# Will this change to a Trainium2 kernel pass its check?

The kernel runs 3 model parts in a row (swinl, vae, smol135) on the 8 cores of one Trainium2 chip. It is written with Tile and Bass and kept as a source tree under src/, which a build step joins into one file. The check builds it, runs it in the instruction-level simulator with the race detector on, and compares the outputs with a reference. The source before the change passes.

## The change

~~~diff
--- a/src/common/consts.py
+++ b/src/common/consts.py
@@ -1,48 +1,55 @@
 from src.common.dt import ALU, BF
-from src.common.stream import issue, landed
-VECTORS = [
-    ("swinl_g_a", 6), ("swinl_b_a", 6), ("swinl_b_q", 3), ("swinl_b_k", 3), ("swinl_g_m", 6), ("swinl_b_m", 6),
-    ("swinl_b_up", 24), ("vae_g_r1", 4), ("vae_b_r1", 4), ("vae_b_c1c", 4), ("vae_time", 4), ("vae_g_r2", 4),
-    ("vae_b_r2", 4), ("vae_b_c2c", 4), ("vae_g_at", 4), ("vae_b_at", 4), ("vae_b_q", 4), ("vae_b_k", 4), ("vae_b_v", 4),
-    ("smol135_g_a", 5), ("smol135_g_m", 5),
+from src.common.stream import landed, ring
+EARLY = [("swinl_g_a", 6), ("swinl_b_a", 6), ("swinl_b_q", 3), ("swinl_b_k", 3)]
+LATE = [
+    ("swinl_g_m", 6), ("swinl_b_m", 6), ("swinl_b_up", 24), ("vae_g_r1", 4), ("vae_b_r1", 4), ("vae_b_c1c", 4), ("vae_time", 4),
+    ("vae_g_r2", 4), ("vae_b_r2", 4), ("vae_b_c2c", 4), ("vae_g_at", 4), ("vae_b_at", 4), ("vae_b_q", 4), ("vae_b_v", 4),
+    ("smol135_g_a", 5), ("smol135_g_m", 5), ("smol135_cos", 1), ("smol135_sin", 1),
 ]
-LOADS = len(VECTORS) + 2
-ROWS = sum(n for _, n in VECTORS)
-LANDED = (14, 16 * LOADS)
-ROW_OF, at = {}, 0
-for name_, n_ in VECTORS:
-    ROW_OF[name_], at = at, at + n_
+L_EARLY = (14, 16 * len(EARLY))
+L_LATE = (14, L_EARLY[1] + 16 * (len(LATE) + 2))
+ROWS = [sum(n for _, n in part) for part in (EARLY, LATE)]
+COLUMN, at_ = {}, 0
+for name_, n_ in EARLY + LATE:
+    COLUMN[name_], at_ = at_, at_ + n_
 def vec(k, name, i=0, n=1):
-    return k.t["vecs"][:, ROW_OF[name] + i : ROW_OF[name] + i + n]
+    return k.t["vecs"][:, COLUMN[name] + i : COLUMN[name] + i + n]
+def loads(k, part):
+    tag, rows, out, row = (L_EARLY, L_LATE)[part], k.t[f"vecrows{part}"], [], 0
+    wait = [(ring(k, L_EARLY[0]), L_EARLY[1])] if part else []
+    for name, n in (EARLY, LATE)[part]:
+        src = k.ins[name]
+        flat = src[:, :].rearrange("o c -> (o c)") if len(src.shape) == 2 else src[:]
+        size = flat.shape[0]
+        if size == 32:
+            out.append((tag, rows[row : row + 1, :].rearrange("o (q c) -> o q c", q=4), flat.rearrange("(o q c) -> o q c", o=1, q=1).to_broadcast([1, 4, 32])))
+        else:
+            full = size // 128
+            out.append((tag, rows[row : row + full, :], flat[: 128 * full].rearrange("(r c) -> r c", c=128), *wait))
+            if full < n:
+                out.append((tag, rows[row + full : row + n, : size - 128 * full], flat[128 * full :].rearrange("(r c) -> r c", r=1)))
+        row, wait = row + n, []
+    return out
 def make(k):
     t, pool, done = k.t, k.pool, k.sem("consts")
-    loads = []
-    for name, n in VECTORS:
-        flat = k.ins[name][:, :].rearrange("o c -> (o c)") if name == "vae_time" else k.ins[name][:]
-        full, row = flat.shape[0] // 128, ROW_OF[name]
-        loads.append((LANDED, t["vecrows"][row : row + full, :], flat[: 128 * full].rearrange("(r c) -> r c", c=128)))
-        if full < n:
-            rest = flat.shape[0] - 128 * full
-            loads.append((LANDED, t["vecrows"][row + full : row + n, :rest], flat[128 * full :].rearrange("(r c) -> r c", r=1)))
-    assert len(loads) == LOADS
-    k.dve.memset(t["vecrows"], 0.0).then_inc(k.sem("consts.clear"), 1)
-    k.act.wait_ge(k.sem("consts.clear"), 1)
-    issue(k, loads, k.act)
     steps = k.sem("consts.steps")
-    pool.memset(t["mhalf"], -0.5).then_inc(done, 1)
     pool.memset(t["ident"], 0.0).then_inc(steps, 1)
     pool.memset(t["flip"], 0.0).then_inc(steps, 1)
     pool.memset(t["ones"], 1.0)
+    pool.memset(t["mhalf"], -0.5).then_inc(done, 1)
     pool.wait_ge(steps, 1)
     pool.affine_select(t["ident"], t["ident"], [[-1, 128]], ALU.not_equal, 1.0, base=0, channel_multiplier=1).then_inc(done, 1)
     pool.wait_ge(steps, 2)
     flip = t["flip"].rearrange("p (j u) -> p j u", j=4)
     pool.affine_select(flip, flip, [[-32, 4], [1, 32]], ALU.not_equal, 1.0, base=-31, channel_multiplier=1).then_inc(done, 1)
-def transpose_vectors(k, bank):
+def clear(k):
+    k.dve.memset(k.t["vecrows1"], 0.0).then_inc(k.sem("consts.clear"), 1)
+def turn(k, part, bank):
+    rows, first = ROWS[part], part * ROWS[0]
     k.pe.wait_ge(k.sem("consts"), 2)
-    k.pe.wait_ge(*landed(k, LANDED))
-    out = k.bank16[bank][:, :ROWS]
-    k.pe.transpose(out, k.t["vecrows"][:ROWS, :], k.t["ident"][:ROWS, :ROWS]).then_inc(k.sem("vecs"), 1)
-    k.dve.wait_ge(k.sem("vecs"), 1)
-    k.dve.tensor_copy(k.t["vecs"][:, :ROWS], out).then_inc(k.sem("vecs"), 1)
+    k.pe.wait_ge(*landed(k, (L_EARLY, L_LATE)[part]))
+    out = k.bank16[bank][:, :rows]
+    k.pe.transpose(out, k.t[f"vecrows{part}"][:rows, :], k.t["ident"][:rows, :rows]).then_inc(k.sem("vecs"), 1)
+    k.dve.wait_ge(k.sem("vecs"), 2 * part + 1)
+    k.dve.tensor_copy(k.t["vecs"][:, first : first + rows], out).then_inc(k.sem("vecs"), 1)
 
--- a/src/schedule.py
+++ b/src/schedule.py
@@ -10,27 +10,32 @@
 from src.vae import attend, conv, hand, query, vout
 from src.vae import loads as vae_loads
 def load(k):
+    stream.issue(k, [*consts.loads(k, 0), *swinl_loads.value_bias(k)], k.act)
     swinl_loads.inputs(k)
-    stream.issue(k, swinl_loads.rows(k), k.act)
-    stream.issue(k, vae_loads.rows(k), k.act)
-    stream.issue(k, smol_loads.angles(k), k.act)
     stream.issue(k, swinl_loads.attention(k))
     swinl_loads.own_rows(k)
-    stream.issue(k, swinl_loads.mlp(k))
+    consts.clear(k)
+    small = [*consts.loads(k, 1), *swinl_loads.rows(k), *vae_loads.rows(k)]
+    k.sp.wait_ge(k.sem("consts.clear"), 1)
+    for i, one in enumerate(swinl_loads.mlp(k)):
+        stream.issue(k, [one, *small[6 * i : 6 * i + 6]])
     stream.issue(k, vae_loads.all_of(k))
-    stream.issue(k, smol_loads.cache(k))
-    stream.issue(k, smol_loads.weights(k))
+    stream.issue(k, smol_loads.cache(k, "k"))
+    stream.issue(k, smol_loads.attention(k, (k.sem("gn2.in"), 16)))
+    stream.issue(k, smol_loads.cache(k, "v"))
+    stream.issue(k, smol_loads.mlp(k, (k.sem("x2r.in"), 16)))
 def swinl(k):
     consts.make(k)
     qkv.prepare(k)
     hand.prepare(k)
     prep.constants(k)
-    consts.transpose_vectors(k, 7)
+    consts.turn(k, 0, 7)
     ln1.run(k)
     qkv.first(k)
     attn.run(k)
     mixx.send(k, "attn.mixed")
     hand.pads(k)
+    consts.turn(k, 1, 3)
     wo.run(k)
     ln2.run(k)
     up.run(k)
@@ -43,8 +48,8 @@
     hand.exchange_edges(k)
     down.matmuls(k, 0, 1, 8, 24)
     down.evacuate(k, 0, 1)
+    hand.edges(k)
     out.send(k, stage0, 0)
-    hand.edges(k)
     down.matmuls(k, 1, 0, 0, 12)
     conv.first_norm(k)
     down.matmuls(k, 1, 0, 12, 18)
@@ -54,12 +59,12 @@
     down.evacuate(k, 1, 0)
     down.matmuls(k, 1, 1, 0, 24)
     down.evacuate(k, 1, 1)
-    out.send(k, stage0, 1)
     query.turn_weights(k)
     prep.rotation(k)
     for chunk in range(3):
         prep.turn_keys(k, chunk, chunk % 2, (k.sem("kT.dve"), 4))
     conv.second_norm(k)
+    out.send(k, stage0, 1)
     conv.second(k)
     conv.residual(k)
     for chunk in range(3, 9):
--- a/src/smol135/config.py
+++ b/src/smol135/config.py
@@ -9,7 +9,6 @@
 FAR = 2.0 ** 100
 BLOCKS = 66
 L_K, L_V, L_QK, L_WV, L_O, L_GU, L_DN = (6, 64), (7, 48), (8, 80), (9, 48), (10, 48), (11, 80), (12, 32)
-L_ROWS = (15, 192)
 B_X, B_MS, B_QK, B_ROT, B_S = 4, 5, 6, (0, 1), 7
 B_MX, B_MB, B_MIX, B_SUM, B_NEW = 4, 5, 2, 3, 6
 B_MT, B_O, B_MS2, B_GU, B_DN, B_OUT = 0, 1, 4, 5, (6, 7), (2, 3)
--- a/src/smol135/loads.py
+++ b/src/smol135/loads.py
@@ -5,30 +5,24 @@
         (tag, out[:, :4], in_[:512].rearrange("(k p) m -> p k m", p=128), *waits),
         (tag, out[:64, 4], in_[512:]),
     ]
-def cache(k):
-    loads = []
-    for tag, name, old in ((c.L_K, "k", 48), (c.L_V, "v", 32)):
-        past = k.ins[f"smol135_{name}_past"][:, :, :, :].rearrange("b j (p n) e -> p (b j) (n e)", p=128)
-        waits = (ring(k, tag[0]), old), (k.sem("up.pe"), 24)
-        loads.append((tag, k.t[f"smol.{name}c"].rearrange("p q n e -> p q (n e)"), past, *waits))
-    return loads
-def weights(k):
-    t, ins = k.t, k.ins
-    w = lambda name: ins[f"smol135_{name}"][:, :]
-    old = lambda slot: (ring(k, slot), 16)
+def cache(k, name):
+    tag, old = (c.L_K, 48) if name == "k" else (c.L_V, 32)
+    past = k.ins[f"smol135_{name}_past"][:, :, :, :].rearrange("b j (p n) e -> p (b j) (n e)", p=128)
+    out = k.t[f"smol.{name}c"].rearrange("p q n e -> p q (n e)")
+    return [(tag, out, past, (ring(k, tag[0]), old), (k.sem("up.pe"), 24))]
+def attention(k, *waits):
+    t, w, old = k.t, lambda name: k.ins[f"smol135_{name}"][:, :], lambda slot: (ring(k, slot), 16)
     return [
-        *split(c.L_QK, t["smol.w_qk"][:, :, : c.DIM], w("w_q"), old(8), (k.sem("down.pe"), 4)),
+        *split(c.L_QK, t["smol.w_qk"][:, :, : c.DIM], w("w_q"), old(8), (k.sem("down.pe"), 4), *waits),
         *split(c.L_QK, t["smol.w_qk"][:, :, c.DIM :], w("w_k")),
         *split(c.L_WV, t["smol.w_v"], w("w_v"), old(9)),
         *split(c.L_O, t["smol.w_o"], w("w_o"), old(10)),
-        *split(c.L_GU, t["smol.w_gu"][:, :, : 2 * c.HID], w("w_gate"), old(11)),
+    ]
+def mlp(k, *waits):
+    t, w, old = k.t, lambda name: k.ins[f"smol135_{name}"][:, :], lambda slot: (ring(k, slot), 16)
+    return [
+        *split(c.L_GU, t["smol.w_gu"][:, :, : 2 * c.HID], w("w_gate"), old(11), *waits),
         *split(c.L_GU, t["smol.w_gu"][:, :, 2 * c.HID :], w("w_up")),
         (c.L_DN, t["smol.w_dn"][: c.HID], w("w_down").rearrange("(k p) m -> p k m", p=c.HID), old(12)),
     ]
-def angles(k):
-    t, ins = k.t, k.ins
-    return [
-        (c.L_ROWS, t["smol.angle"][32 * q : 32 * q + 32, i : i + 1], ins[f"smol135_{n}"][:, :].rearrange("o c -> c o"))
-        for q in range(4) for i, n in enumerate(("cos", "sin"))
-    ]
 
--- a/src/smol135/plan.py
+++ b/src/smol135/plan.py
@@ -54,7 +54,7 @@
         ("smol.y2", [576], BF, "sffn", "end"),
     ),
     *stack(
-        203680,
+        203936,
         ("smol.onesf", [128], F32, "start", "end"),
         ("smol.maskL", [128], BF, "start", "scores"),
         ("smol.maskR", [18], BF, "start", "scores"),
@@ -62,7 +62,6 @@
         ("smol.sel", [16], F32, "start", "end"),
         ("smol.i2", [64], BF, "start", "sqkv"),
         ("smol.rot", [64], BF, "start", "sqkv"),
-        ("smol.angle", [2], BF, "start", "sqkv"),
         ("smol.sign", [1], F32, "start", "sqkv"),
         ("smol.cosin", [2], F32, "start", "sqkv"),
         ("smol.xo", [5, 2], BF, "start", "sqkv"),
--- a/src/smol135/prep.py
+++ b/src/smol135/prep.py
@@ -1,3 +1,4 @@
+from src.common.consts import vec
 from src.common.dt import ALU
 from src.common.stream import landed
 from src.smol135 import config as c
@@ -37,10 +38,9 @@
     ident, i2, rot, cosin = t["ident"], t["smol.i2"], t["smol.rot"], t["smol.cosin"]
     k.dve.wait_ge(k.sem("consts"), 3)
     k.dve.wait_ge(k.sem("smol.consts"), 7)
-    k.dve.wait_ge(*landed(k, c.L_ROWS))
     k.dve.tensor_tensor(i2, ident[:, :64], ident[:, 64:], ALU.add).then_inc(s, 1)
-    k.dve.tensor_copy(cosin[:, 0:1], t["smol.angle"][:, 0:1]).then_inc(s, 1)
-    k.dve.tensor_tensor(cosin[:, 1:2], t["smol.angle"][:, 1:2], t["smol.sign"], ALU.mult).then_inc(s, 1)
+    k.dve.tensor_copy(cosin[:, 0:1], vec(k, "smol135_cos")).then_inc(s, 1)
+    k.dve.tensor_tensor(cosin[:, 1:2], vec(k, "smol135_sin"), t["smol.sign"], ALU.mult).then_inc(s, 1)
     k.dve.wait_ge(s, 3)
     k.dve.tensor_scalar(rot, i2, cosin[:, 0:1], None, ALU.mult).then_inc(s, 1)
     k.dve.wait_ge(s, 4)
--- a/src/swinl/attn.py
+++ b/src/swinl/attn.py
@@ -14,7 +14,6 @@
     pe_program(k)
     dve_program(k)
     act_program(k)
-    pool_program(k)
 def scores(k, i):
     g, b = divmod(i, c.BLOCKS)
     t, out = k.t, k.bank[c.B_S[i % RING_S]][:, : c.WIN]
@@ -95,6 +94,12 @@
             q = s // 2 - 1
             k.dve.wait_ge(k.sem("attn.exp"), 2 * q + 2)
             k.dve.reciprocal(rin[:, 2 * q : 2 * q + 2], total[:, 2 * q : 2 * q + 2]).then_inc(k.sem("attn.rin"), 1)
+        if s % 2 and 3 <= s <= c.TILES + 1:
+            q = (s - 3) // 2
+            k.dve.wait_ge(k.sem("attn.rin"), q + 1)
+            for i in (2 * q, 2 * q + 1):
+                tile = k.t["swinl.p"][:, i % RING_P]
+                k.dve.tensor_scalar(tile, tile, rin[:, i : i + 1], None, ALU.mult).then_inc(k.sem("attn.scaled"), 1)
         q = (s - LAG - 2) // 2
         if s % 2 == 0 and 0 <= q < PAIRS and q % 5 not in ON_ACT:
             copy(k, q, k.dve)
@@ -132,9 +137,4 @@
 def mix_copy(k, g):
     k.act.wait_ge(k.sem("attn.mix"), g + 1)
     k.act.copy(k.t["swinl.mixT"][:, g], k.bank[c.B_MIX[g % 2]][:, : c.WIN]).then_inc(k.sem("attn.mixed"), 1)
-def pool_program(k):
-    p, rin = k.t["swinl.p"], k.t["swinl.rin"]
-    for i in range(c.TILES):
-        k.pool.wait_ge(k.sem("attn.rin"), i // 2 + 1)
-        k.pool.tensor_scalar(p[:, i % RING_P], p[:, i % RING_P], rin[:, i : i + 1], None, ALU.mult).then_inc(k.sem("attn.scaled"), 1)
 
--- a/src/swinl/config.py
+++ b/src/swinl/config.py
@@ -12,7 +12,7 @@
 L_X = ((0, 16), (1, 16), (2, 16))
 L_Q, L_K, L_V, L_BIAS, L_XR, L_O = (3, 16), (4, 16), (5, 16), (6, 48), (7, 32), (8, 16)
 L_UP, L_DOWN = ((9, 16), (10, 16), (11, 16)), ((12, 16), (13, 16))
-L_ROWS = (15, 192)
+L_BV, L_ROWS = (15, 16), (15, 64)
 B_Q, B_K, B_V = 6, 7, (0, 1, 2)
 B_S, B_PT, B_MIX = (0, 1, 2), (3, 4, 5), (6, 7)
 B_WO = ((0, 1), (2, 3))
--- a/src/swinl/loads.py
+++ b/src/swinl/loads.py
@@ -1,5 +1,6 @@
 from concourse import bass
 from src.common import exchange, stream
+from src.common.stream import landed
 from src.swinl import config as c
 def ktiles(ap):
     return ap.rearrange("(k p) m -> p k m", p=128)
@@ -34,12 +35,12 @@
         *[(c.L_UP[i], t["swinl.w_up"][:, :, 1024 * i : 1024 * (i + 1)], up[:, :, 1024 * i : 1024 * (i + 1)]) for i in range(3)],
         *[(c.L_DOWN[i], t["swinl.w_down"][:, 12 * i : 12 * (i + 1)], down[:, 12 * i : 12 * (i + 1)]) for i in range(2)],
     ]
+def value_bias(k):
+    return [(c.L_BV, k.t["swinl.bv"], k.ins["swinl_b_v"][:].partition_broadcast(128))]
 def rows(k):
-    t, ins = k.t, k.ins
-    row = lambda name: ins[name][:].rearrange("(o c) -> o c", o=1)
+    t, row = k.t, lambda name: k.ins[name][:].rearrange("(o c) -> o c", o=1)
     return [
-        (c.L_ROWS, t["swinl.bv"], ins["swinl_b_v"][:].partition_broadcast(128)),
-        (c.L_ROWS, t["swinl.rows"][0:1, 0], row("swinl_b_o")),
+        (c.L_ROWS, t["swinl.rows"][0:1, 0], row("swinl_b_o"), landed(k, c.L_BV)),
         (c.L_ROWS, t["swinl.rows"][0:1, 1], row("swinl_b_down")),
     ]
 
--- a/src/swinl/plan.py
+++ b/src/swinl/plan.py
@@ -53,7 +53,8 @@
         ("ident", [128], BF, "start", "end"),
         ("flip", [128], BF, "start", "attn"),
         ("ones", [128], BF, "start", "end"),
-        ("vecrows", [128], BF, "start", "start"),
+        ("vecrows0", [128], BF, "start", "start"),
+        ("vecrows1", [128], BF, "start", "wo"),
         ("vecs", [128], F32, "start", "end"),
         ("mhalf", [8], F32, "start", "end"),
         ("vae.row_o", [512], BF, "start", "vout"),
--- a/src/swinl/qkv.py
+++ b/src/swinl/qkv.py
@@ -42,7 +42,7 @@
     out, src = k.t["swinl.kT"][:, g], k.bank[c.B_K][:, : c.WIN]
     k.act.activation(out, src, ACT.Identity, bias=vec(k, "swinl_b_k", g)).then_inc(k.sem("qkv.act"), 1)
 def v_evacuate(k):
-    k.dve.wait_ge(*landed(k, c.L_ROWS))
+    k.dve.wait_ge(*landed(k, c.L_BV))
     for i in range(3):
         k.dve.wait_ge(k.sem("qkv.pe"), 3 + i)
         k.dve.tensor_tensor(k.t["swinl.v"][:, i], k.bank[c.B_V[i]][:, : c.HALF], k.t["swinl.bv"], ALU.add).then_inc(k.sem("qkv.dve"), 1)
--- a/src/vae/config.py
+++ b/src/vae/config.py
@@ -7,7 +7,7 @@
 Q = OWN + SHARED
 EPS, SCALE = 1e-6, 0.044194174
 L_C1, L_K, L_Q, L_C2, L_V, L_O = (0, 32), (1, 32), (2, 32), (3, 32), (4, 32), (5, 32)
-L_ROWS = (15, 192)
+L_ROWS = (15, 64)
 B_HAND, B_GROUP = 0, 1
 B_C1, B_C2 = (2, 3, 4, 5), (0, 1, 6, 7)
 B_KT = (0, 1)
~~~

## Review

The diff moves constant loads, queue order, a scaling loop and tile plans. This look asks which files src holds, so that both sides of each changed wait can be opened.

~~~text
$ wc -l src/*
    1 src/NAME
  206 src/build.py
   30 src/common/arena.py
    5 src/common/banks.py
   47 src/common/consts.py
   13 src/common/ctx.py
    9 src/common/dt.py
   31 src/common/exchange.py
   38 src/common/groupnorm.py
    8 src/common/layout.py
   10 src/common/norms.py
    5 src/common/pe.py
    5 src/common/stages.py
   13 src/common/stream.py
   16 src/main.py
  108 src/schedule.py
   16 src/smol135/config.py
  118 src/smol135/ffn.py
   33 src/smol135/loads.py
   39 src/smol135/mix.py
   71 src/smol135/plan.py
   62 src/smol135/prep.py
   89 src/smol135/qkv.py
   51 src/smol135/scores.py
  139 src/swinl/attn.py
   22 src/swinl/config.py
   29 src/swinl/down.py
   42 src/swinl/ln1.py
   41 src/swinl/ln2.py
   44 src/swinl/loads.py
   31 src/swinl/mixx.py
   13 src/swinl/out.py
   63 src/swinl/plan.py
   67 src/swinl/qkv.py
   23 src/swinl/up.py
   30 src/swinl/wo.py
   64 src/vae/attend.py
   21 src/vae/config.py
   81 src/vae/conv.py
   47 src/vae/hand.py
   20 src/vae/loads.py
   54 src/vae/plan.py
   87 src/vae/query.py
   63 src/vae/vout.py
 2005 total
~~~

The listing shows src/swinl/attn.py at 139 lines, where the diff moves the scaling from Pool to DVE. This look asks which semaphores order scores, scaling, transposes and copies.

~~~text
$ cat -n src/swinl/attn.py | sed -n '1,80p'
1	from src.common.dt import ACT, ALU, AX
2	from src.common.stream import landed
3	from src.swinl import config as c
4	from src.swinl import qkv
5	LAG = 4
6	RING_S, RING_P, RING_T = 3, 6, 3
7	PAIRS = c.TILES // 2
8	ON_ACT = (1, 3)
9	LATER = {2: ("q", 1), 4: ("k", 1), 6: ("q", 2), 8: ("k", 2)}
10	def copies(q, on_act):
11	    mine = [p for p in range(5) if (p in ON_ACT) == on_act]
12	    return len(mine) * (q // 5) + sum(p <= q % 5 for p in mine)
13	def run(k):
14	    pe_program(k)
15	    dve_program(k)
16	    act_program(k)
17	    pool_program(k)
18	def scores(k, i):
19	    g, b = divmod(i, c.BLOCKS)
20	    t, out = k.t, k.bank[c.B_S[i % RING_S]][:, : c.WIN]
21	    if i >= RING_S:
22	        k.pe.wait_ge(k.sem("attn.exp"), i - RING_S + 1)
23	    if b == 0:
24	        k.pe.wait_ge(k.sem("qkv.dve"), (4, 5, 6)[g])
25	        k.pe.wait_ge(k.sem("qkv.act"), (2, 4, 6)[g])
26	    first = 288 - 32 * b
27	    k.pe.matmul(out, t["flip"], t["swinl.bias"][:, g, first : first + c.WIN], start=True, stop=False)
28	    k.pe.matmul(out, t["swinl.qbd"][:, g, b], t["swinl.kT"][:, g], start=False, stop=True).then_inc(k.sem("attn.scores"), 1)
29	def turn(k, q):
30	    bank, p = k.bank16[c.B_PT[q % RING_T]], k.t["swinl.p"]
31	    if q >= RING_T:
32	        k.pe.wait_ge(k.sem("attn.copy_act" if (q - RING_T) % 5 in ON_ACT else "attn.copy_dve"), copies(q - RING_T, (q - RING_T) % 5 in ON_ACT))
33	    for odd in (0, 1):
34	        i = 2 * q + odd
35	        k.pe.wait_ge(k.sem("attn.scaled"), i + 1)
36	        tile = p[:, i % RING_P]
37	        for chunk in (0, 1):
38	            k.pe.transpose(bank[:, 256 * chunk + 128 * odd : 256 * chunk + 128 * (odd + 1)], tile[:, 128 * chunk : 128 * (chunk + 1)], k.t["ident"])
39	        last = k.pe.transpose(bank[64 * odd : 64 * odd + 64, 512:640], tile[:, 256:320], k.t["ident"])
40	    last.then_inc(k.sem("attn.turned"), 1)
41	def mix(k, g):
42	    v, pT, bank = k.t["swinl.v"], k.t["swinl.pT"][:, g % 2], k.bank[c.B_MIX[g % 2]]
43	    k.pe.wait_ge(k.sem("attn.copy_act"), copies(5 * g + 4, True))
44	    k.pe.wait_ge(k.sem("attn.copy_dve"), copies(5 * g + 4, False))
45	    if g == 0:
46	        k.pe.wait_ge(k.sem("qkv.act"), 6)
47	        k.pe.wait_ge(k.sem("qkv.dve"), 6)
48	    if g == 2:
49	        k.pe.wait_ge(k.sem("attn.mixed"), 1)
50	    for step in range(4):
51	        if step == 3:
52	            k.pe.wait_ge(k.sem("attn.half"), g + 1)
53	        for j in range(4):
54	            head = slice(128 * g + 32 * j, 128 * g + 32 * j + 32)
55	            out = bank[32 * j : 32 * j + 32, : c.WIN]
56	            if step in (0, 2):
57	                chunk = step // 2
58	                rhs = pT[:, :, 256 * chunk : 256 * (chunk + 1)].rearrange("p q (o h u) -> p q o h u", o=2, h=4)[:, :, :, j]
59	                lhsT = v[:, chunk, head]
60	                out = out.rearrange("p (q o u) -> p q o u", q=5, o=2)
61	            else:
62	                odd = step // 2
63	                rows = slice(64 * odd, 64 * odd + 64)
64	                rhs = pT[rows, :, 512 + 32 * j : 544 + 32 * j]
65	                lhsT = v[rows, 2, head]
66	                out = out.rearrange("p (q o u) -> p q o u", q=5, o=2)[:, :, odd]
67	            last = k.pe.matmul(out, lhsT, rhs, start=step == 0, stop=step == 3)
68	        if step == 1:
69	            last.then_inc(k.sem("attn.half"), 1)
70	    last.then_inc(k.sem("attn.mix"), 1)
71	def pe_program(k):
72	    k.pe.wait_ge(k.sem("consts"), 3)
73	    k.pe.wait_ge(*landed(k, c.L_BIAS))
74	    for s in range(c.TILES + LAG + 2):
75	        if s in LATER:
76	            kind, g = LATER[s]
77	            (qkv.q_matmuls if kind == "q" else qkv.k_matmuls)(k, g)
78	        if s < c.TILES:
79	            scores(k, s)
80	        if s >= LAG and (s - LAG) % 2 and (s - LAG) // 2 < PAIRS:
~~~

The lines show attn.turn waiting for attn.scaled. The hazards are DVE order in attn, bank 3 for the second transpose, and SP queue blocking. This look asks how attn's DVE loop and ACT loop are ordered.

~~~text
$ cat -n src/swinl/attn.py | sed -n '78,139p'
78	        if s < c.TILES:
79	            scores(k, s)
80	        if s >= LAG and (s - LAG) % 2 and (s - LAG) // 2 < PAIRS:
81	            q = (s - LAG) // 2
82	            turn(k, q)
83	            if q % 5 == 0 and q:
84	                mix(k, q // 5 - 1)
85	    mix(k, 2)
86	def dve_program(k):
87	    nmx, total, rin = k.t["swinl.nmx"], k.t["swinl.sum"], k.t["swinl.rin"]
88	    for s in range(c.TILES + LAG + 4):
89	        if s < c.TILES:
90	            k.dve.wait_ge(k.sem("attn.scores"), s + 1)
91	            k.dve.tensor_reduce(nmx[:, s : s + 1], k.bank[c.B_S[s % RING_S]][:, : c.WIN], AX.X, ALU.max, negate=True).then_inc(k.sem("attn.max"), 1)
92	        if s in LATER and LATER[s][0] == "q":
93	            qkv.q_evacuate(k, LATER[s][1], k.dve, 4 + 2 * LATER[s][1])
94	        if s % 2 == 0 and 2 <= s <= c.TILES:
95	            q = s // 2 - 1
96	            k.dve.wait_ge(k.sem("attn.exp"), 2 * q + 2)
97	            k.dve.reciprocal(rin[:, 2 * q : 2 * q + 2], total[:, 2 * q : 2 * q + 2]).then_inc(k.sem("attn.rin"), 1)
98	        q = (s - LAG - 2) // 2
99	        if s % 2 == 0 and 0 <= q < PAIRS and q % 5 not in ON_ACT:
100	            copy(k, q, k.dve)
101	def copy(k, q, engine):
102	    engine.wait_ge(k.sem("attn.turned"), q + 1)
103	    if q >= 10:
104	        engine.wait_ge(k.sem("attn.mix"), 1)
105	    out, in_ = k.t["swinl.pT"][:, q // 5 % 2, q % 5], k.bank16[c.B_PT[q % RING_T]][:, :640]
106	    if engine is k.act:
107	        k.act.copy(out, in_).then_inc(k.sem("attn.copy_act"), 1)
108	    else:
109	        k.dve.tensor_copy(out, in_).then_inc(k.sem("attn.copy_dve"), 1)
110	def act_program(k):
111	    p, nmx, total = k.t["swinl.p"], k.t["swinl.nmx"], k.t["swinl.sum"]
112	    for s in range(c.TILES + LAG + 4):
113	        if s < c.TILES:
114	            k.act.wait_ge(k.sem("attn.max"), s + 1)
115	            if s >= RING_P:
116	                k.act.wait_ge(k.sem("attn.turned"), (s - RING_P) // 2 + 1)
117	            k.act.activation(
118	                p[:, s % RING_P], k.bank[c.B_S[s % RING_S]][:, : c.WIN], ACT.Exp, bias=nmx[:, s : s + 1], accum_out=total[:, s : s + 1],
119	            ).then_inc(k.sem("attn.exp"), 1)
120	        if s in LATER:
121	            kind, g = LATER[s]
122	            if kind == "q":
123	                qkv.q_evacuate(k, g, k.act, 4 + 2 * g)
124	            else:
125	                qkv.k_evacuate(k, g, 5 + 2 * g)
126	        q = (s - LAG - 2) // 2
127	        if s % 2 == 0 and 0 <= q < PAIRS and q % 5 in ON_ACT:
128	            copy(k, q, k.act)
129	        if s % 2 == 0 and q in (6, 11):
130	            mix_copy(k, q // 5 - 1)
131	    mix_copy(k, 2)
132	def mix_copy(k, g):
133	    k.act.wait_ge(k.sem("attn.mix"), g + 1)
134	    k.act.copy(k.t["swinl.mixT"][:, g], k.bank[c.B_MIX[g % 2]][:, : c.WIN]).then_inc(k.sem("attn.mixed"), 1)
135	def pool_program(k):
136	    p, rin = k.t["swinl.p"], k.t["swinl.rin"]
137	    for i in range(c.TILES):
138	        k.pool.wait_ge(k.sem("attn.rin"), i // 2 + 1)
139	        k.pool.tensor_scalar(p[:, i % RING_P], p[:, i % RING_P], rin[:, i : i + 1], None, ALU.mult).then_inc(k.sem("attn.scaled"), 1)
~~~

In attn.py the DVE scaling at odd step s takes tiles s-3 and s-2 after the reciprocal of step s-1, lines 94-97, while PE turns them at step s+2, lines 80-82; no cycle shows there. The second transpose puts vectors in bank 3. This look asks whether wo's first matmul waits for the DVE copy of bank 3.

~~~text
$ cat -n src/swinl/wo.py | sed -n '1,30p'
1	from src.common import pe
2	from src.common.stream import landed
3	from src.swinl import config as c
4	from src.swinl.mixx import COUNT
5	def run(k):
6	    t, ident = k.t, k.t["ident"]
7	    mixall, w, xr, brow = t["swinl.mixall"], t["swinl.w_o"], t["swinl.xr"], t["swinl.rows"]
8	    def out(part, half):
9	        lo, hi = c.CUTS[half]
10	        return k.bank[c.B_WO[part][half]][: c.PART[part], : hi - lo]
11	    def heads(part, half, g):
12	        lo, hi = c.CUTS[half]
13	        cols = slice(c.COLS[part], c.COLS[part + 1])
14	        return [(mixall[:, 3 * hh + g, cols], w[:, 3 * hh + g, lo:hi]) for hh in (0, 1)]
15	    k.pe.wait_ge(*landed(k, c.L_XR))
16	    k.pe.wait_ge(*landed(k, c.L_ROWS))
17	    k.pe.wait_ge(*landed(k, c.L_O))
18	    k.pe.wait_ge(k.sem("attn.exp"), c.TILES)
19	    k.pe.wait_ge(k.sem("attn.copy_dve"), 9)
20	    for part in (0, 1):
21	        n = c.PART[part]
22	        for half, (lo, hi) in enumerate(c.CUTS):
23	            pe.group(k, out(part, half), [(ident[:n, :n], xr[:n, part, lo:hi]), (t["ones"][0:1, :n], brow[0:1, 0, lo:hi])], stop=False)
24	    for g in range(c.GROUPS):
25	        k.pe.wait_ge(k.sem(f"mixx.in{g}"), COUNT)
26	        for part in (0, 1):
27	            for half in (0, 1):
28	                last = pe.group(k, out(part, half), heads(part, half, g), start=False, stop=g == 2)
29	                if g == 2:
30	                    last.then_inc(k.sem("wo.pe"), 1)
~~~

The changed vecs tile is now filled in two parts. This look asks which lines read vec or wait on the vecs semaphore.

~~~text
$ grep -rnE 'vec\(|sem\("vecs"\)|vae_b_k|import.*consts' src
src/swinl/ln2.py:35:            gain, bias = vec(k, "swinl_g_m", kt), vec(k, "swinl_b_m", kt)
src/swinl/up.py:23:        k.act.activation(hidT[:, m], src, ACT.Gelu_apprx_tanh, bias=vec(k, "swinl_b_up", m)).then_inc(k.sem("up.act"), 1)
src/swinl/qkv.py:38:            last = k.dve.tensor_scalar(out, in_, vec(k, "swinl_b_q", g)[rows], c.SCALE, ALU.add, ALU.mult)
src/swinl/qkv.py:43:    k.act.activation(out, src, ACT.Identity, bias=vec(k, "swinl_b_k", g)).then_inc(k.sem("qkv.act"), 1)
src/swinl/qkv.py:60:    k.dve.tensor_scalar(k.t["swinl.bqs"], vec(k, "swinl_b_q", 0, 3), c.SCALE, None, ALU.mult).then_inc(k.sem("qkv.bqs"), 1)
src/swinl/ln1.py:33:    k.dve.wait_ge(k.sem("vecs"), 2)
src/swinl/ln1.py:35:        src, gain, bias = k.bank16[kt][:, : c.WIN], vec(k, "swinl_g_a", kt), vec(k, "swinl_b_a", kt)
src/swinl/ln1.py:37:            k.act.wait_ge(k.sem("vecs"), 2)
src/vae/vout.py:31:            k.act.activation(mv[:, co], src, ACT.Identity, bias=vec(k, "vae_b_v", co)).then_inc(k.sem("tiles.act"), 1)
src/vae/vout.py:34:            k.dve.tensor_scalar(mv[:, co], src, vec(k, "vae_b_v", co), None, ALU.add).then_inc(k.sem("tiles.dve"), 1)
src/vae/query.py:43:    groupnorm.affine(k, 2, "gn3", stats, vec(k, "vae_g_at", 0, 4), vec(k, "vae_b_at", 0, 4), k.bank[c.B_GROUP3], c.EPS)
src/vae/query.py:65:            k.act.activation(qT[:, co], src, ACT.Identity, bias=vec(k, "vae_b_q", co)).then_inc(on_act, 1)
src/vae/query.py:68:            k.dve.tensor_scalar(qT[:, co], src, vec(k, "vae_b_q", co), None, ALU.add).then_inc(on_dve, 1)
src/vae/conv.py:29:    k.dve.tensor_tensor(t["vae.shift"], vec(k, "vae_b_c1c", 0, 4), vec(k, "vae_time", 0, 4), ALU.add)
src/vae/conv.py:32:    groupnorm.affine(k, 0, "gn1", stats, vec(k, "vae_g_r1", 0, 4), vec(k, "vae_b_r1", 0, 4), k.bank[c.B_GROUP], c.EPS)
src/vae/conv.py:53:    groupnorm.affine(k, 1, "gn2", stats, vec(k, "vae_g_r2", 0, 4), vec(k, "vae_b_r2", 0, 4), k.bank[c.B_GROUP], c.EPS, shift=t["vae.shift"])
src/vae/conv.py:70:            x2[:, co], k.bank[c.B_C2[co]][:, : c.OWN], vec(k, "vae_b_c2c", co), t["vae.xT"][:, co, c.HALO : c.HALO + c.OWN], ALU.add, ALU.add,
src/schedule.py:2:from src.common import consts, exchange, stream
src/common/consts.py:6:    ("vae_b_r2", 4), ("vae_b_c2c", 4), ("vae_g_at", 4), ("vae_b_at", 4), ("vae_b_q", 4), ("vae_b_k", 4), ("vae_b_v", 4),
src/common/consts.py:15:def vec(k, name, i=0, n=1):
src/common/consts.py:45:    k.pe.transpose(out, k.t["vecrows"][:ROWS, :], k.t["ident"][:ROWS, :ROWS]).then_inc(k.sem("vecs"), 1)
src/common/consts.py:46:    k.dve.wait_ge(k.sem("vecs"), 1)
src/common/consts.py:47:    k.dve.tensor_copy(k.t["vecs"][:, :ROWS], out).then_inc(k.sem("vecs"), 1)
src/smol135/ffn.py:38:    gain = vec(k, "smol135_g_m", 0, 5).unsqueeze(2)
src/smol135/qkv.py:28:    gain = vec(k, "smol135_g_a", 0, 5).unsqueeze(2).to_broadcast([128, 5, c.OWN])
~~~

The whole list of vec readers names no vae_b_k reader. wo lines 15-19 wait for XR, ROWS, O, attn.exp and attn.copy_dve 9, with no vecs wait. This look asks what B_WO, PART and CUTS are.

~~~text
$ cat -n src/swinl/config.py | sed -n '1,22p'
1	WIN, DIM, HID = 320, 768, 3072
2	KT = DIM // 128
3	HALF = DIM // 2
4	GROUPS, BLOCKS = 3, 10
5	TILES = GROUPS * BLOCKS
6	SCALE, EPS = 0.176776695, 1e-5
7	PART = (96, 64)
8	COLS = (0, 96, 160)
9	HT = HID // 128
10	ROWS = (128, 128, 64)
11	SPAN = 608
12	L_X = ((0, 16), (1, 16), (2, 16))
13	L_Q, L_K, L_V, L_BIAS, L_XR, L_O = (3, 16), (4, 16), (5, 16), (6, 48), (7, 32), (8, 16)
14	L_UP, L_DOWN = ((9, 16), (10, 16), (11, 16)), ((12, 16), (13, 16))
15	L_ROWS = (15, 192)
16	B_Q, B_K, B_V = 6, 7, (0, 1, 2)
17	B_S, B_PT, B_MIX = (0, 1, 2), (3, 4, 5), (6, 7)
18	B_WO = ((0, 1), (2, 3))
19	B_LN2 = ((4, 5), (6, 7))
20	B_UP = (0, 1, 2, 3)
21	B_DOWN = ((4, 5), (6, 7))
22	CUTS = ((0, 512), (512, 768))
~~~

wo has no vecs wait before its bank writes at lines 20-23. This look asks whether bank and bank16 name the same PSUM bytes.

~~~text
$ grep -rnE '.*' src/common/banks.py
1:from src.common.dt import BF, F32
2:BANKS = 8
3:def place(nc):
4:    wide = [nc.alloc_psum_tensor(f"bank{b}", [128, 512], F32) for b in range(BANKS)]
5:    return [w[:] for w in wide], [w.bitcast(BF)[:] for w in wide]
~~~

B_WO line 18 gives bank 3 to part 1 half 1; bank16 is a bitcast of the same bank. This look asks whether the pe group helper adds a wait of its own before a matmul.

~~~text
$ grep -rnE '.*' src/common/pe.py
1:def group(k, out, pairs, start=True, stop=True):
2:    last = None
3:    for i, (lhsT, rhs) in enumerate(pairs):
4:        last = k.pe.matmul(out, lhsT, rhs, start=start and i == 0, stop=stop and i == len(pairs) - 1)
5:    return last
~~~

pe.group adds no wait. This look asks whether the context adds dependencies of its own to engine instructions.

~~~text
$ grep -rnE '.*' src/common/ctx.py
1:from src.common import arena, banks
2:class Ctx:
3:    def __init__(self, tc, ins, outs):
4:        self.tc, self.nc, self.ins, self.outs = tc, tc.nc, ins, outs
5:        nc = tc.nc
6:        self.pe, self.act, self.dve, self.pool, self.sp = nc.tensor, nc.scalar, nc.vector, nc.gpsimd, nc.sync
7:        self.t = arena.place(nc)
8:        self.bank, self.bank16 = banks.place(nc)
9:        self.named = {}
10:    def sem(self, name):
11:        if name not in self.named:
12:            self.named[name] = self.tc.alloc_semaphore(name.replace(".", "_"), fresh=True)
13:        return self.named[name]
~~~

The race on bank 3 stands unless the framework adds order. This look asks which code sets up engines, waits and loads at the end of src/schedule.py.

~~~text
$ cat -n src/schedule.py | sed -n '73,108p'
73	def smol135(k):
74	    smol_qkv.tokens(k)
75	    smol_qkv.norm(k)
76	    smol_qkv.project(k)
77	    smol_qkv.rotate(k)
78	    scores.matmuls(k)
79	    smol_qkv.values(k)
80	    scores.softmax(k)
81	    mix.matmuls(k)
82	    conv.preload(k, ACT.Silu)
83	    ffn.project(k)
84	    ffn.norm(k)
85	    ffn.hidden(k)
86	    ffn.down(k)
87	    ffn.total(k)
88	def finish(k):
89	    for _, rank in exchange.arms(k.pool):
90	        k.pool.wait_ge(k.sem("sent"), mixx.sent(rank) + 6 * 16 + 4 * 8)
91	    out.arrived(k)
92	    vout.arrived(k)
93	def run(tc, ins, outs):
94	    k = Ctx(tc, ins, outs)
95	    nc = tc.nc
96	    stage0 = nc.dram_tensor("y0_stage", [1280, 768], BF)
97	    stage1 = nc.dram_tensor("y1_stage", [768, 512], BF)
98	    with tc.tile_critical():
99	        load(k)
100	        swinl(k)
101	        vae(k, stage0, stage1)
102	        smol135(k)
103	        finish(k)
104	    for arm in tc.SwitchCoreId([mybir.EngineType.SP], n=128):
105	        if arm.logical % 8 == 0:
106	            nc.sync.dma_start(outs[2][:, :], k.t["smol.y2"][:16])
107	            nc.sync.dma_start(outs[1][:, :], stage1[:, :])
108	            nc.sync.dma_start(outs[0][:, :], stage0[:, :])
~~~

run at schedule.py lines 98-103 places all parts in one tile_critical block and ctx.py line 6 gives bare engines, so between engines only the written waits order bank 3. This look asks whether the SP loads ahead of the late vectors hold a wait that may block.

~~~text
$ cat -n src/swinl/loads.py | sed -n '1,44p'
1	from concourse import bass
2	from src.common import exchange, stream
3	from src.swinl import config as c
4	def ktiles(ap):
5	    return ap.rearrange("(k p) m -> p k m", p=128)
6	def inputs(k):
7	    x, xw = k.ins["swinl_x"], k.t["swinl.xw"]
8	    for _, r in exchange.arms(k.sp):
9	        w0 = c.WIN * (r // 2)
10	        stream.issue(k, [(c.L_X[i], xw[: c.ROWS[i], i], x[w0 + 128 * i : w0 + 128 * i + c.ROWS[i], :]) for i in range(3)])
11	def own_rows(k):
12	    x, xr = k.ins["swinl_x"], k.t["swinl.xr"]
13	    for _, r in exchange.arms(k.sp):
14	        a, b = c.PART
15	        stream.issue(k, [
16	            (c.L_XR, xr[:a, 0], x[a * r : a * r + a, :]),
17	            (c.L_XR, xr[:b, 1], x[768 + b * r : 768 + b * r + b, :]),
18	        ])
19	def attention(k):
20	    t, ins = k.t, k.ins
21	    bias = ins["swinl_pos_bias"]
22	    table = lambda g: bass.AP(bias, 4 * g * 2559 + 960, [[2559, 4], [1, 32], [1, c.SPAN]])
23	    return [
24	        (c.L_Q, t["swinl.w_q"], ktiles(ins["swinl_w_q"][:, :])),
25	        (c.L_K, t["swinl.w_k"], ktiles(ins["swinl_w_k"][:, :])),
26	        (c.L_V, t["swinl.w_v"], ktiles(ins["swinl_w_v"][:, :])),
27	        *[(c.L_BIAS, t["swinl.bias"][:, g], table(g)) for g in range(c.GROUPS)],
28	    ]
29	def mlp(k):
30	    t, ins = k.t, k.ins
31	    up, down = ktiles(ins["swinl_w_up"][:, :]), ktiles(ins["swinl_w_down"][:, :])
32	    return [
33	        (c.L_O, t["swinl.w_o"], ktiles(ins["swinl_w_o"][:, :])),
34	        *[(c.L_UP[i], t["swinl.w_up"][:, :, 1024 * i : 1024 * (i + 1)], up[:, :, 1024 * i : 1024 * (i + 1)]) for i in range(3)],
35	        *[(c.L_DOWN[i], t["swinl.w_down"][:, 12 * i : 12 * (i + 1)], down[:, 12 * i : 12 * (i + 1)]) for i in range(2)],
36	    ]
37	def rows(k):
38	    t, ins = k.t, k.ins
39	    row = lambda name: ins[name][:].rearrange("(o c) -> o c", o=1)
40	    return [
41	        (c.L_ROWS, t["swinl.bv"], ins["swinl_b_v"][:].partition_broadcast(128)),
42	        (c.L_ROWS, t["swinl.rows"][0:1, 0], row("swinl_b_o")),
43	        (c.L_ROWS, t["swinl.rows"][0:1, 1], row("swinl_b_down")),
44	    ]
~~~

No load in mlp (lines 33-36) carries a wait. The bank 3 overlap between turn and wo remains: turn is placed before wo.run, and wo.py lines 15-19 hold no wait for the vecs copy. The question is whether the check reports that overlap.

## Verdict

1. The change splits the constant vectors and adds consts.turn(k, 1, 3) just before wo.run. PE transposes 92 columns into bank16[3] and raises vecs to 3; DVE waits for 3, then copies the bank and raises vecs to 4.
2. Before, one transpose used bank 7 ahead of ln1, where ln1.py lines 33 and 37 wait for vecs 2.
3. banks.py lines 4-5 make bank16[3] a bitcast of bank[3]. B_WO (config.py line 18) gives bank 3 to part 1, half 1: 64 partitions, 256 F32 columns. These bytes include part of the copy's source.
4. wo.py lines 15-19 wait for loads, attn.exp and attn.copy_dve 9. copies(14, False) is 9, reached by the attention copies ahead of the new copy on DVE. Lines 20-23 then write bank 3 before any mixx wait; pe.group adds none. ctx.py line 6 and tile_critical show bare engines. The PE write and the DVE read are unordered: a data race.
5. Attention scaling on DVE waits for attn.rin, and PE turns the pair two steps later; no cycle was found.
6. SP loads ahead of the late vectors carry no blocking wait.
7. Groupnorm and query internals were not opened; likely harmless. Step 4 weighs most.

Forecast: data race.

## The check

~~~text
tile_stack_swinl_vae_smol135.py: 42 modules, 1848 lines
E   concourse.bass_interp.WorkerRaceCondition: Worker process crashed during simulation: 1 (exit code 1), 2 (exit code 1), 3 (exit code 1), 4 (exit code 1), 5 (exit code 1), 6 (exit code 1), 7 (exit code 1), 8 (exit code 1)
E   Worker 1 raised bass_rust.PsumBankConflict: PSUM bank conflict (core 0): PE WRITE(bank3) and the earlier DVE READ(bank3) both use PSUM bank 3, partitions 0-31, and nothing orders them: the earlier instruction is DVE instruction #112 and engine PE is only synchronized with DVE instructions through #111. Two engines may not access one 2048-byte PSUM bank within the same 32-partition quadrant at the same time, reads included and whether or not their bytes overlap (here partitions 0-127 on DVE and 0-63 on PE): the bank is one single-ported RAM per partition and the hardware does not arbitrate. On trn2 the NEFF runs to completion and NRT reports TRAINIUM_NC_ERROR_TYPE_PSUM_COLLISION (NRT_EXEC_COMPLETED_WITH_ERR, code 1004), a colliding read can return corrupted data and a colliding Activation or DVE write is mostly dropped; measured for every pairing of a PE write, an Activation read or write and a DVE read or write in one block, clean across quadrants and across banks. Order the two with a semaphore wait, or put them on different banks. (neuron-cc's scheduler fences such pairs, in a 
E   Prior Instruction I-8314 : DVE TensorCopy wait:S[vecs]>=3 out=[dt.float32@timed_kernel/vecs_134_set+18:[[128, 128], [1, 92]]] in=[dt.bfloat16@bank3_set:[[1024, 128], [1, 92]]]  update:S[vecs]++1 layer=timed_kernel
E   Current Instruction I-8326 :  PE Matmult out=[dt.float32@bank3_set:[[512, 64], [1, 256]]] in=[dt.bfloat16@timed_kernel/swinl_xr_116_set+1280:[[1536, 64], [1, 256]], dt.bfloat16@timed_kernel/ident_129_set:[[128, 64], [1, 64]]] start_tensor_calc=True stop_tensor_calc=False tile_size=(64, 64) tile_position=(0, 0)  layer=timed_kernel
E   Prior READ AP: PhysicalAccessPattern(ap=[[1024, 128], [1, 92]], offset=0, dtype=dt.bfloat16, dynamic_ap_info=None, memref='bank3', memsetref='bank3_set', shape_register=None, bass_ap=None)
E   Current WRITE AP: PhysicalAccessPattern(ap=[[512, 64], [1, 256]], offset=0, dtype=dt.float32, dynamic_ap_info=None, memref='bank3', memsetref='bank3_set', shape_register=None, bass_ap=None)
E   Prior Instruction Traceback:
E     File "test_sim_stack_swinl_vae_smol135.py", line 1161, in test_tile_stack_swinl_vae_smol135
E       _rtest()
E     File "test_sim_stack_swinl_vae_smol135.py", line 867, in test_tile_stack_swinl_vae_smol135
E       _ret = tile_stack_swinl_vae_smol135_kernel(tc, ins, outs)
E     File "src/main.py:16, in tile_stack_swinl_vae_smol135_kernel
E       schedule__run(tc, ins, outs)
E     File "src/schedule.py:105, in schedule__run
E       schedule__swinl(k)
E     File "src/schedule.py:38, in schedule__swinl
E       common_consts__turn(k, 1, 3)
E     File "src/common/consts.py:54, in common_consts__turn
E       k.dve.tensor_copy(k.t["vecs"][:, first : first + rows], out).then_inc(k.sem("vecs"), 1)
E   Current Instruction Traceback:
E     File "test_sim_stack_swinl_vae_smol135.py", line 1161, in test_tile_stack_swinl_vae_smol135
E       _rtest()
E     File "test_sim_stack_swinl_vae_smol135.py", line 867, in test_tile_stack_swinl_vae_smol135
E       _ret = tile_stack_swinl_vae_smol135_kernel(tc, ins, outs)
E     File "src/main.py:16, in tile_stack_swinl_vae_smol135_kernel
E       schedule__run(tc, ins, outs)
E     File "src/schedule.py:105, in schedule__run
E       schedule__swinl(k)
E     File "src/schedule.py:39, in schedule__swinl
E       swinl_wo__run(k)
E     File "src/swinl/wo.py:23, in swinl_wo__run
E       common_pe__group(k, out(part, half), [(ident[:n, :n], xr[:n, part, lo:hi]), (t["ones"][0:1, :n], brow[0:1, 0, lo:hi])], stop=False)
E     File "src/common/pe.py:4, in common_pe__group
E       last = k.pe.matmul(out, lhsT, rhs, start=start and i == 0, stop=stop and i == len(pairs) - 1)
E   (The other workers' errors are in this exception's `raised`, and on stderr.)
1 failed
~~~

## Finding the cause

The check names the bank 3 overlap of wo's matmul with the DVE copy from turn. Banks 4 and 5 are next written in ln2 behind normed, ln2.py line 26. This look asks on which engine normalize raises normed, since DVE order would then cover the copy.

~~~text
$ cat -n src/common/norms.py | sed -n '1,10p'
1	from src.common.dt import ALU
2	def row_stats(k, st, mv, chunks, sem):
3	    for i, ap in enumerate(chunks):
4	        k.dve.bn_stats(st[:, i], ap).then_inc(sem, 1)
5	def rstd(k, out, var, mhalf, eps, sem, value):
6	    k.pool.tensor_scalar(out, var, eps, None, ALU.add).then_inc(sem, 1)
7	    k.pool.wait_ge(sem, value - 1)
8	    k.pool.tensor_tensor(out, out, mhalf, ALU.pow).then_inc(sem, 1)
9	def normalize(k, out, in_, mean, rs):
10	    return k.dve.tensor_scalar(out, in_, mean, rs, ALU.subtract, ALU.mult)
~~~

norms.py lines 9-10 answer it: normalize runs on DVE, so normed at ln2.py line 25 follows the copy in DVE order, and PE waits for normed at line 26 before writing banks 4 and 5. The open question is whether moving the late transpose to bank 4 passes the check.

The message names PE's matmul in wo.py line 23, writing bank 3 on partitions 0-63, against the earlier DVE copy of bank 3 into vecs from consts.py line 54. The new schedule line consts.turn(k, 1, 3) set it off: PE transposes into bank 3, raises vecs to 3 and goes straight on to wo.run, whose last wait ahead of line 23 is attn.copy_dve 9, one DVE instruction short of the copy. B_WO gives bank 3 to part 1, half 1. Bank 4 is free there: attn.mix for group 2 waits for attn.copy_act 6 and attn.copy_dve 9 on PE, so the attention copies are done, and the next PE write in that bank, in ln2, waits for normed, which DVE raises after the copy.

~~~diff
--- a/src/schedule.py
+++ b/src/schedule.py
@@ -35,7 +35,7 @@
     attn.run(k)
     mixx.send(k, "attn.mixed")
     hand.pads(k)
-    consts.turn(k, 1, 3)
+    consts.turn(k, 1, 4)
     wo.run(k)
     ln2.run(k)
     up.run(k)
~~~

The check likely passes. With the late transpose in bank 4, wo writes banks 0 to 3 without meeting the vecs copy, and ln2 reaches bank 4 after normed. The early start of wo stays without an added wait. Query and groupnorm internals were not opened, so a second fault there is possible.

~~~text
tile_stack_swinl_vae_smol135.py: 42 modules, 1848 lines
Relative error of output 0 in the simulator: 4.070e-03
Relative error of output 1 in the simulator: 4.721e-03
Relative error of output 2 in the simulator: 5.783e-03
1 passed
~~~

## Why

consts.turn(k, 1, 3) had PE transpose the late vectors into bank 3 and DVE copy them into vecs. wo.run follows, and B_WO gives bank 3 to part 1, half 1. Lines 15-19 of wo.py wait for attn.copy_dve 9 but not for vecs 4, so nothing ordered the matmul of line 23 with the copy: the check raised PsumBankConflict, with PE synchronized through DVE instruction 111 and the copy at 112. With only the bank changed to 4, outside B_WO, the check passed; that run does not isolate the later order on bank 4.

In these runs, the bank of the transposed vectors failed where PE's next write to it was covered only up to the DVE instruction before the copy, and held where that write waited for a DVE increment after the copy.

Read before the verdict: src/swinl/attn.py:1-80, src/swinl/attn.py:78-139, src/swinl/wo.py:1-30, src/swinl/config.py:1-22, src/schedule.py:73-108, src/swinl/loads.py:1-44.
